# Will this change to a Trainium2 kernel pass its check?

The kernel runs 3 model parts in a row (nomic, lumina, bloom560) on the 8 cores of one Trainium2 chip. It is written with Tile and Bass and kept as a source tree under src/, which a build step joins into one file. The check builds it, runs it in the instruction-level simulator with the race detector on, and compares the outputs with a reference. The source before the change passes.

## The change

~~~diff
--- a/src/bloom/attend.py
+++ b/src/bloom/attend.py
@@ -26,22 +26,31 @@
     k.stream.release(wv, done)
     yield
     k.t["b_vn"] = k.free[1] = act.do([done], nc.scalar.copy, k.at("b_vn")[:], acc)
-def softmax(k, scored):
-    nc, pe, dve, act = k.nc, k.pe, k.dve, k.act
-    s, sn = k.bank(2)[0:32, :], k.bank(0)[0:32, 0:1]
+def scores(k, scored):
+    nc, pe, dve = k.nc, k.pe, k.dve
+    turned, sn = k.bank(2)[:, 0:128].rearrange("p (j b h) -> p j b h", j=4, h=2), k.bank(0)[0:32, 0:1]
     pe.wait(k.t["b_q"], k.free[2], k.free[0])
     for b in range(16):
-        lhsT = k.at("b_qbd")[:, 32 * b : 32 * b + 32]
-        nc.tensor.matmul(s, lhsT, k.at("b_kT")[:, b, :, :], start=b == 0, stop=b == 15)
-        inst = nc.tensor.matmul(sn, lhsT, k.at("b_kn")[:, b : b + 1], start=b == 0, stop=b == 15)
-        if b in (5, 10):
+        for j in range(4):
+            nc.tensor.matmul(turned[:, j, b, :], k.at("b_kT")[:, b, j, :], k.at("b_qbd")[:, 34 * b : 34 * b + 2], start=True, stop=True)
+        inst = nc.tensor.matmul(sn, k.at("b_qbd")[:, 32 * b : 32 * b + 32], k.at("b_kn")[:, b : b + 1], start=b == 0, stop=b == 15)
+        if b == 7:
             yield
     done = pe.tick(inst)
     scored(done)
     yield
+    copied = dve.do([done], nc.vector.tensor_copy, k.at("b_sT")[:], k.bank(2)[:, 0:128])
+    yield
+    pe.wait(copied, k.t["b_ident"])
+    for j in range(4):
+        inst = nc.tensor.transpose(k.bank(2)[0:32, 128 * j : 128 * j + 128], k.at("b_sT")[:, 32 * j : 32 * j + 32], k.at("b_ident")[:])
+    k.t["b_s"] = pe.tick(inst)
+    yield
+def softmax(k):
+    nc, dve, act = k.nc, k.dve, k.act
     sc, pn = k.at("b_sc"), k.at("b_pn")
-    dve.do([done, k.t["b_bias"]], nc.vector.scalar_tensor_tensor, sc[:, 0:512], s, 0.125, k.at("b_bias")[:], MUL, ADD)
-    k.free[2] = k.free[0] = done = dve.do([], nc.vector.tensor_scalar, sc[:, 512:513], sn, 0.125, None, MUL)
+    dve.do([k.t["b_s"], k.t["b_bias"]], nc.vector.scalar_tensor_tensor, sc[:, 0:512], k.bank(2)[0:32, :], 0.125, k.at("b_bias")[:], MUL, ADD)
+    k.free[2] = k.free[0] = done = dve.do([], nc.vector.tensor_scalar, sc[:, 512:513], k.bank(0)[0:32, 0:1], 0.125, None, MUL)
     yield
     done = dve.do([done], nc.vector.tensor_reduce, k.at("b_negm")[:], sc[:], X, MAX, negate=True)
     done = act.do([done], nc.scalar.activation, sc[:], sc[:], EXP, bias=k.at("b_negm")[:], accum_out=k.at("b_sum")[:])
@@ -82,6 +91,7 @@
     yield
     yield from norm(k, k.at("b_x"), k.at("b_x"), ready, "g_a", "b_a")
     yield from project(k)
-    yield from softmax(k, scored)
+    yield from scores(k, scored)
+    yield from softmax(k)
     yield from mix(k)
 
--- a/src/bloom/plan.py
+++ b/src/bloom/plan.py
@@ -9,7 +9,7 @@
     return pack(
         at, ("b_bias", (32, 512), F32), ("b_qbd", (128, 512), BF), ("b_sel", (2, 32), BF), ("b_slope", (2, 1), BF), ("b_neg", (32, 1), F32), ("b_bv", (1, 128), BF),
         ("b_part0", f, BF), ("b_x16", f, BF), ("b_x", f, BF), ("b_c", f, F32), ("b_sq", f, BF), ("b_ln", (128, 16), F32), ("b_r", (128, 16), F32), ("b_t", f, F32),
-        ("b_hT", f, BF), ("b_hT2", (128, KB, 16, 2), BF), ("b_kn", (128, 16), BF), ("b_vn", (32, 128), BF), ("b_sc", (32, 513), F32),
+        ("b_hT", f, BF), ("b_hT2", (128, KB, 16, 2), BF), ("b_kn", (128, 16), BF), ("b_vn", (32, 128), BF), ("b_sT", (128, 128), F32), ("b_ident", (128, 128), F32), ("b_sc", (32, 513), F32),
         ("b_pn", (32, 513), BF), ("b_negm", (32, 1), F32), ("b_sum", (32, 1), F32), ("b_rec", (32, 1), F32), ("b_last", (32, 1), F32), ("b_diag", (32, 32), BF),
         ("b_pT", (128, 4, 32), BF), ("b_half", (128, 16), F32), ("b_mix", (128, 16), BF), ("b_x1", f, F32), ("b_xb", f, BF),
         ("b_pre", (128, 4, 16), F32), ("b_cube", (128, 4, 16), F32), ("b_tanh", (128, 4, 16), F32), ("b_hid", (128, 4, 16), BF), ("b_part", (128, 128), BF),
--- a/src/bloom/setup.py
+++ b/src/bloom/setup.py
@@ -9,6 +9,7 @@
     nc, pool, bias = k.nc, k.pool, k.at("b_bias")
     k.t["b_dist"] = pool.do([pool.now], nc.gpsimd.iota, bias[:].rearrange("p (j n) -> p j n", j=4), [[-1, 4], [-4, 128]], base=S, channel_multiplier=0, allow_small_or_imprecise_dtypes=True)
     k.t["b_zero"] = pool.do([pool.now], nc.gpsimd.memset, k.at("b_qbd")[:], 0.0)
+    k.t["b_ident"] = pool.do([pool.now], nc.gpsimd.tensor_copy, k.at("b_ident")[:], k.ident)
 def run(k, bank):
     nc, pe, dve = k.nc, k.pe, k.dve
     bias, sel, neg = k.at("b_bias"), k.at("b_sel"), k.at("b_neg")
~~~

## Review

The diff adds two tiles, b_sT and b_ident, in src/bloom/plan.py ahead of b_sc, and rewrites the score step in src/bloom/attend.py. First question: at which base address does src/bloom/plan.py start packing, and which tiles follow the two new ones?

~~~text
$ cat -n src/bloom/plan.py | sed -n '1,40p'
1	from src.bloom.config import KB
2	from src.common.arena import pack
3	from src.common.names import BF, F32
4	from src.common.stream import matrix
5	def persist(values, keys):
6	    return {**pack(values, ("b_vv", (128, 16, 2, 4, 64), BF)), **pack(keys, ("b_kT", (128, 16, 4, 128), BF))}
7	def work(at):
8	    f = (128, KB, 16)
9	    return pack(
10	        at, ("b_bias", (32, 512), F32), ("b_qbd", (128, 512), BF), ("b_sel", (2, 32), BF), ("b_slope", (2, 1), BF), ("b_neg", (32, 1), F32), ("b_bv", (1, 128), BF),
11	        ("b_part0", f, BF), ("b_x16", f, BF), ("b_x", f, BF), ("b_c", f, F32), ("b_sq", f, BF), ("b_ln", (128, 16), F32), ("b_r", (128, 16), F32), ("b_t", f, F32),
12	        ("b_hT", f, BF), ("b_hT2", (128, KB, 16, 2), BF), ("b_kn", (128, 16), BF), ("b_vn", (32, 128), BF), ("b_sc", (32, 513), F32),
13	        ("b_pn", (32, 513), BF), ("b_negm", (32, 1), F32), ("b_sum", (32, 1), F32), ("b_rec", (32, 1), F32), ("b_last", (32, 1), F32), ("b_diag", (32, 32), BF),
14	        ("b_pT", (128, 4, 32), BF), ("b_half", (128, 16), F32), ("b_mix", (128, 16), BF), ("b_x1", f, F32), ("b_xb", f, BF),
15	        ("b_pre", (128, 4, 16), F32), ("b_cube", (128, 4, 16), F32), ("b_tanh", (128, 4, 16), F32), ("b_hid", (128, 4, 16), BF), ("b_part", (128, 128), BF),
16	        ("b_total", f, F32), ("b_yT", f, BF), ("b_y2", (16, 1024), BF),
17	    )
18	def loads_keys(ins):
19	    keys = ins["bloom560_k_past"]
20	    return [("b_k", (128, 8, 256), [((0, 0), keys[b : b + 4].rearrange("b h (p j) e -> p (b h) (j e)", j=4))]) for b in range(0, 16, 4)]
21	def loads(ins):
22	    i = lambda n: ins["bloom560_" + n]
23	    qk = ("b_qk", (128, 8, 256), [(0, i("w_q")), (128, i("w_k"))])
24	    return [qk, ("b_v", (128, 8, 128), [(0, i("w_v"))])] + matrix("b_o", i("w_o"), 8, 256) + matrix("b_up", i("w_up"), 8, 256) + matrix("b_down", i("w_down"), 4, 512)
~~~

The diff splits softmax in src/bloom/attend.py into scores and softmax with other yields and reuses bank 2. Question: which waits, bank releases and yields surround the score step in the unchanged file, and where is b_qbd filled?

~~~text
$ cat -n src/bloom/attend.py | sed -n '1,80p'
1	from src.bloom import first
2	from src.bloom.norm import norm
3	from src.common.names import ADD, BF, EXP, MAX, MUL, X
4	def project(k):
5	    nc, pe, dve, act, hT = k.nc, k.pe, k.dve, k.act, k.t["b_hT"]
6	    wide = dve.do([hT], nc.vector.tensor_copy, k.at("b_hT2")[:], k.at("b_hT")[:].unsqueeze(3).to_broadcast([128, 8, 16, 2]))
7	    qk, wv = k.stream.take("b_qk"), k.stream.take("b_v")
8	    acc = k.bank(0)[:, 0:32].rearrange("p (n t) -> p n t", n=2)
9	    pe.wait(hT, k.free[0])
10	    for n in range(2):
11	        for b in range(8):
12	            inst = nc.tensor.matmul(acc[:, n, :], qk[:, b, n * 128 : n * 128 + 128], k.at("b_hT")[:, b, :], start=b == 0, stop=b == 7)
13	    done = pe.tick(inst)
14	    k.stream.release(qk, done)
15	    q = acc[:, 0, :]
16	    for h in range(2):
17	        rows = slice(64 * h, 64 * h + 64)
18	        dve.do([done, k.t["b_zero"]], nc.vector.tensor_scalar, k.at("b_qbd")[rows, h::34], q[rows, :], k.vec("bloom560_b_q")[rows, :], None, ADD)
19	    k.t["b_q"] = k.free[0] = dve.do([], nc.vector.tensor_scalar, k.at("b_kn")[:], acc[:, 1, :], k.vec("bloom560_b_k"), None, ADD)
20	    yield
21	    acc = k.bank(1)[0:32, 0:128]
22	    pe.do([k.free[1], k.t["b_small"], wide], nc.tensor.matmul, acc, k.ones[0:1, 0:32], k.at("b_bv")[:], start=True, stop=False)
23	    for b in range(8):
24	        inst = nc.tensor.matmul(acc, k.at("b_hT2")[:, b, :, :].rearrange("p t h -> p (t h)"), wv[:, b, :], start=False, stop=b == 7)
25	    done = pe.tick(inst)
26	    k.stream.release(wv, done)
27	    yield
28	    k.t["b_vn"] = k.free[1] = act.do([done], nc.scalar.copy, k.at("b_vn")[:], acc)
29	def softmax(k, scored):
30	    nc, pe, dve, act = k.nc, k.pe, k.dve, k.act
31	    s, sn = k.bank(2)[0:32, :], k.bank(0)[0:32, 0:1]
32	    pe.wait(k.t["b_q"], k.free[2], k.free[0])
33	    for b in range(16):
34	        lhsT = k.at("b_qbd")[:, 32 * b : 32 * b + 32]
35	        nc.tensor.matmul(s, lhsT, k.at("b_kT")[:, b, :, :], start=b == 0, stop=b == 15)
36	        inst = nc.tensor.matmul(sn, lhsT, k.at("b_kn")[:, b : b + 1], start=b == 0, stop=b == 15)
37	        if b in (5, 10):
38	            yield
39	    done = pe.tick(inst)
40	    scored(done)
41	    yield
42	    sc, pn = k.at("b_sc"), k.at("b_pn")
43	    dve.do([done, k.t["b_bias"]], nc.vector.scalar_tensor_tensor, sc[:, 0:512], s, 0.125, k.at("b_bias")[:], MUL, ADD)
44	    k.free[2] = k.free[0] = done = dve.do([], nc.vector.tensor_scalar, sc[:, 512:513], sn, 0.125, None, MUL)
45	    yield
46	    done = dve.do([done], nc.vector.tensor_reduce, k.at("b_negm")[:], sc[:], X, MAX, negate=True)
47	    done = act.do([done], nc.scalar.activation, sc[:], sc[:], EXP, bias=k.at("b_negm")[:], accum_out=k.at("b_sum")[:])
48	    yield
49	    yield
50	    done = dve.do([done], nc.vector.reciprocal, k.at("b_rec")[:], k.at("b_sum")[:])
51	    k.t["b_pn"] = dve.do([done], nc.vector.tensor_scalar, pn[:], sc[:], k.at("b_rec")[:], None, MUL)
52	    yield
53	def mix(k):
54	    nc, pe, dve, act = k.nc, k.pe, k.dve, k.act
55	    pn, pT = k.at("b_pn"), k.at("b_pT")
56	    tp = k.bank(0, BF)[:, 0:128].rearrange("p (j r) -> p j r", j=4)
57	    pe.wait(k.t["b_pn"], k.free[0])
58	    for j in range(4):
59	        inst = nc.tensor.transpose(tp[:, j, :], pn[:, 128 * j : 128 * j + 128], k.ident[0:32, 0:32])
60	    k.free[0] = turned = act.do([pe.tick(inst)], nc.scalar.copy, pT[:], tp)
61	    last = dve.do([k.t["b_pn"]], nc.vector.tensor_copy, k.at("b_last")[:], pn[:, 512:513])
62	    diag = dve.do([last], nc.vector.tensor_scalar, k.at("b_diag")[:], k.ident[0:32, 0:32], k.at("b_last")[:], None, MUL)
63	    yield
64	    o = k.bank(1)[:, 0:64].rearrange("p (b c) -> p b c", b=16)
65	    pe.do([diag, k.t["b_vn"], k.free[1]], nc.tensor.matmul, o[:, :, 0::3], k.at("b_vn")[:], k.at("b_diag")[:].rearrange("p (b h) -> p b h", h=2), start=True, stop=False, skip_group_check=True)
66	    pe.wait(turned, k.t["b_vv"])
67	    for b in range(16):
68	        for h in range(2):
69	            for j in (0, 2):
70	                values = k.at("b_vv")[:, b, h, j : j + 2, :].rearrange("p j e -> p (j e)")
71	                inst = nc.tensor.matmul(o[:, b, 2 * h : 2 * h + 2], values, pT[:, j : j + 2, 2 * b + h], start=False, stop=(b, h, j) == (15, 1, 2), skip_group_check=True)
72	        if b % 4 == 3 and b < 15:
73	            yield
74	    done, half = pe.tick(inst), k.at("b_half")
75	    lower, upper = slice(0, 64), slice(64, 128)
76	    for h, to, other in ((0, lower, upper), (1, upper, lower)):
77	        moved = dve.do([done], nc.vector.tensor_copy, half[to, :], o[other, :, 2 * h + 1 - h])
78	    for h, rows in enumerate((lower, upper)):
79	        k.free[1] = k.t["b_mix"] = dve.do([moved], nc.vector.tensor_tensor, k.at("b_mix")[rows, :], o[rows, :, 2 * h + h], half[rows, :], ADD)
80	def steps(k, scored):
~~~

The lines show the tile order, but the base is the argument at of work, not set in src/bloom/plan.py; b_qbd is filled at src/bloom/attend.py line 18 after b_zero. From pack and work: where are the arenas laid out, and where are b_zero and setup started?

~~~text
$ grep -rnE 'pack\(|work\(|persist\(|b_zero|b_dist|b_bias|"b_s"|b_ident|\bscored|setup\.|bloom\.(steps|setup|plan|attend|first)' src
src/bloom/setup.py:9:    nc, pool, bias = k.nc, k.pool, k.at("b_bias")
src/bloom/setup.py:10:    k.t["b_dist"] = pool.do([pool.now], nc.gpsimd.iota, bias[:].rearrange("p (j n) -> p j n", j=4), [[-1, 4], [-4, 128]], base=S, channel_multiplier=0, allow_small_or_imprecise_dtypes=True)
src/bloom/setup.py:11:    k.t["b_zero"] = pool.do([pool.now], nc.gpsimd.memset, k.at("b_qbd")[:], 0.0)
src/bloom/setup.py:14:    bias, sel, neg = k.at("b_bias"), k.at("b_sel"), k.at("b_neg")
src/bloom/setup.py:19:    k.t["b_bias"] = dve.do([done, k.t["b_dist"]], nc.vector.tensor_scalar, bias[:], bias[:], neg[:], None, MUL)
src/bloom/plan.py:5:def persist(values, keys):
src/bloom/plan.py:6:    return {**pack(values, ("b_vv", (128, 16, 2, 4, 64), BF)), **pack(keys, ("b_kT", (128, 16, 4, 128), BF))}
src/bloom/plan.py:7:def work(at):
src/bloom/plan.py:9:    return pack(
src/bloom/plan.py:10:        at, ("b_bias", (32, 512), F32), ("b_qbd", (128, 512), BF), ("b_sel", (2, 32), BF), ("b_slope", (2, 1), BF), ("b_neg", (32, 1), F32), ("b_bv", (1, 128), BF),
src/bloom/attend.py:18:        dve.do([done, k.t["b_zero"]], nc.vector.tensor_scalar, k.at("b_qbd")[rows, h::34], q[rows, :], k.vec("bloom560_b_q")[rows, :], None, ADD)
src/bloom/attend.py:29:def softmax(k, scored):
src/bloom/attend.py:40:    scored(done)
src/bloom/attend.py:43:    dve.do([done, k.t["b_bias"]], nc.vector.scalar_tensor_tensor, sc[:, 0:512], s, 0.125, k.at("b_bias")[:], MUL, ADD)
src/bloom/attend.py:80:def steps(k, scored):
src/bloom/attend.py:85:    yield from softmax(k, scored)
src/schedule.py:59:        setup.load(k)
src/schedule.py:60:        setup.constants(k)
src/schedule.py:104:    bloom = after(5, b_attend.steps(k, lambda scored: k.stream.open(BEHIND_SCORES, scored)))
src/common/arena.py:11:def pack(at, *rows):
src/common/plan.py:10:    const = pack(0, ("ident", (128, 128), BF), ("ones", (128, 128), BF), ("rows", (128, 128), BF), ("table", (128, 128), F32), ("eps", (128, 3), F32))
src/common/plan.py:11:    kept = lumina.persist(end(const))
src/common/plan.py:14:    over = pack(end(kept), ("l_sum0", received[0], BF), ("l_sum4", received[4], BF), ("l_rows0", (PARTS[0][1], 1536), BF))
src/common/plan.py:15:    recv1 = pack(end(folded), ("l_zsA", (128, 8, 384), BF), ("l_zsB", (128, 8, 384), BF), ("n_recv", (96, 8, 160), BF))
src/common/plan.py:16:    recv2 = pack(
src/common/plan.py:20:    heads = pack(
src/common/plan.py:24:    ring = pack(SLAB - SLOTS * 4096, *((f"ring{i}", (128, 2048), BF) for i in range(SLOTS)))
src/common/plan.py:26:    first = nomic.work(end(heads))
src/common/plan.py:28:    second = lumina.work(heads["qT"].at, end(heads))
src/common/plan.py:29:    low = bloom.persist(second["l_pT1"].end, ring[f"ring{TURNED.start}"].at)
src/common/plan.py:30:    third = bloom.work(low["b_vv"].end)
src/common/plan.py:31:    sum1 = pack(end(low), ("l_sum1", received[1], BF))
src/common/plan.py:32:    h = pack(ring[f"ring{KEPT.stop}"].at, ("l_recvA", (128, 8, 128), BF), ("l_recvB", (128, 8, 64), BF), *((f"l_h2_{q}", shape, BF) for q, shape in received.items()))
src/nomic/plan.py:5:def work(at):
src/nomic/plan.py:6:    keep = pack(at, ("n_own", (80, 2, 768), BF), ("n_ownT", (128, KB, OWN), BF))
src/nomic/plan.py:7:    front = pack(
src/nomic/plan.py:11:    attn = pack(end(keep), ("n_mix", (128, QT, 192), BF), ("n_send", (96, 8, OWN), BF), ("n_pT0", (128, KT, 384), BF), ("n_pT1", (128, KT, 384), BF))
src/nomic/plan.py:12:    tail = pack(
src/nomic/attend.py:6:    finish = lambda item, mixed: pack(k, range(*item[1:]), mixed) if item[0] == HEADS - 1 else None
src/nomic/attend.py:8:def pack(k, tiles, ready):
(53 lines in all)
~~~

The arenas are laid out in src/common/plan.py, with bloom.work placed at line 30 after b_vv, and setup.constants is called at src/schedule.py line 60. From line 30 of that plan: which other groups overlap the bloom work area, and is there a limit at its end?

~~~text
$ cat -n src/common/plan.py | sed -n '1,60p'
1	from src.bloom import plan as bloom
2	from src.common.arena import SLAB, Buffer, end, pack
3	from src.common.names import BF, F32
4	from src.lumina import plan as lumina
5	from src.lumina.config import KB, PARTS
6	from src.nomic import plan as nomic
7	SLOTS, KEPT, ONCE, TURNED = 28, range(10, 21), range(4), range(4, 8)
8	BEHIND_OPROJ, BEHIND_SCORES, BEHIND_H2 = range(28, 29), range(29, 33), range(33, 34)
9	def whole():
10	    const = pack(0, ("ident", (128, 128), BF), ("ones", (128, 128), BF), ("rows", (128, 128), BF), ("table", (128, 128), F32), ("eps", (128, 3), F32))
11	    kept = lumina.persist(end(const))
12	    folded = lumina.folded(end(kept))
13	    received = {q: (128, 8, KB * n) for q, (_, n) in enumerate(PARTS)}
14	    over = pack(end(kept), ("l_sum0", received[0], BF), ("l_sum4", received[4], BF), ("l_rows0", (PARTS[0][1], 1536), BF))
15	    recv1 = pack(end(folded), ("l_zsA", (128, 8, 384), BF), ("l_zsB", (128, 8, 384), BF), ("n_recv", (96, 8, 160), BF))
16	    recv2 = pack(
17	        end(folded), *((n, (128, 8, 128), BF) for n in ("b_x16s", "b_px", "b_parts")), ("b_every", (128, 8, 16), BF), ("l_mixA", (128, 8, 128), BF), ("l_mixB", (128, 8, 64), BF),
18	        *((f"l_rows{q}", (PARTS[q][1], 1536), BF) for q in (2, 3)),
19	    )
20	    heads = pack(
21	        max(end(recv1), end(recv2)), ("qT", (128, 3, 1024), BF), ("kT", (128, 3, 1280), BF), ("v", (128, 10, 3, 65), BF),
22	        *((f"{n}{i}", s, t) for i in range(2) for n, s, t in (("part", (128, 4, 3), F32), ("negm", (128, 4), BF), ("recip", (128, 4), F32))),
23	    )
24	    ring = pack(SLAB - SLOTS * 4096, *((f"ring{i}", (128, 2048), BF) for i in range(SLOTS)))
25	    down = lumina.sums(ring["ring0"].at)
26	    first = nomic.work(end(heads))
27	    tabs = lumina.tables(end(first))
28	    second = lumina.work(heads["qT"].at, end(heads))
29	    low = bloom.persist(second["l_pT1"].end, ring[f"ring{TURNED.start}"].at)
30	    third = bloom.work(low["b_vv"].end)
31	    sum1 = pack(end(low), ("l_sum1", received[1], BF))
32	    h = pack(ring[f"ring{KEPT.stop}"].at, ("l_recvA", (128, 8, 128), BF), ("l_recvB", (128, 8, 64), BF), *((f"l_h2_{q}", shape, BF) for q, shape in received.items()))
33	    late_slots = {
34	        f"ring{i}": Buffer(at + 4096 * j, [128, 2048], BF)
35	        for at, slots in ((down["l_part1"].end, BEHIND_OPROJ), (low["b_kT"].at, BEHIND_SCORES), (h["l_h2_2"].at, BEHIND_H2))
36	        for j, i in enumerate(slots)
37	    }
38	    assert late_slots["ring28"].end == ring[f"ring{ONCE.stop - 1}"].end and end(second) <= low["b_vv"].end and end(third) <= ring["ring0"].at
39	    assert low["b_kT"].end == ring[f"ring{TURNED.stop - 1}"].end == late_slots["ring32"].end
40	    n_w = {"n_w": Buffer(folded["l_w"].at, [128, 3, 6, 192], BF)}
41	    rows = {f"l_rows{q}": Buffer({**over, **recv2}[n].at, [PARTS[q][1], 1536], BF) for q, n in ((1, "l_mixA"), (4, "l_rows0"))}
42	    late = {f"l_sum{q}": Buffer(h[n].at, list(received[q]), BF) for q, n in ((2, "l_h2_1"), (3, "l_recvA"))}
43	    assert late["l_sum3"].end <= h["l_h2_1"].at and late["l_sum2"].end <= h["l_h2_2"].at
44	    assert end(over) <= end(folded) and end(tabs) <= ring["ring0"].at and end(h) <= SLAB
45	    assert end(sum1) <= ring[f"ring{KEPT.start}"].at, f"{end(sum1)} past slot {KEPT.start} at {ring[f'ring{KEPT.start}'].at}"
46	    parts = [const, kept, folded, over, recv1, recv2, heads, first, tabs, second, down, low, third, sum1, ring, h, late, late_slots, n_w, rows]
47	    out = {name: b for part in parts for name, b in part.items()}
48	    assert sum(map(len, parts)) == len(out), "two buffers of one name"
49	    return out
50	def loads(ins):
51	    n_o, n_ffn = nomic.loads(ins)
52	    l_qkv, l_o, l_ffn = lumina.loads(ins)
53	    return lumina.loads_mod(ins) + n_o + n_ffn[:18] + l_qkv + n_ffn[18:] + bloom.loads_keys(ins), l_o + l_ffn + bloom.loads(ins), "b_k"
~~~

That same list puts setup.constants at src/schedule.py line 60 and bloom's steps at line 104. From these two lines: what has been waited for when pool.now is taken, what runs interleaved with bloom's steps, and on which events does the stream open?

~~~text
$ cat -n src/schedule.py | sed -n '40,119p'
40	        heads.clear_max(k)
41	        l_inputs.tables(k)
42	        warm(k, 7, 6)
43	        oproj.run(k)
44	        ffn.run(k)
45	        z.run(k)
46	    ex.send("zA", k.at("l_zA")[:].rearrange("p b c -> p (b c)"))
47	    with section(k, "nomic_rows"):
48	        fold.split_bias(k)
49	        output.run(k)
50	    ex.send("zB", k.at("l_zB")[:].rearrange("p b c -> p (b c)"))
51	    with section(k, "bloom_keys"):
52	        cache.keys(k, 0)
53	    store_own_y0(k)
54	def lumina(k, ex):
55	    with section(k, "lumina_attention", k.dve):
56	        attention = l_attend.attention(k)
57	        l_qkv.run(k, lambda: k.stream.go("b_qk", k.pe.now), attention)
58	        k.section.finish(k.pool, [k.at(n) for n in ("l_zsA", "l_zsB", "l_w")], k.pe.now)
59	        setup.load(k)
60	        setup.constants(k)
61	        cache.load_values(k)
62	        attention.run()
63	    ex.send_to_first("y0", k.at("n_y0")[:].rearrange("p h c -> p (h c)"), lambda: store_y0(k, ex))
64	    ex.next_group()
65	    ex.send("mixA", k.at("l_mixA")[:])
66	    ex.send("mixB", k.at("l_mixB")[:])
67	    with section(k, "lumina_oproj"):
68	        l_oproj.run(k)
69	    for q in range(len(PARTS)):
70	        with section(k, f"lumina_h{q}"):
71	            l_oproj.part(k, q)
72	        if q < 2:
73	            send_h(k, ex, q)
74	    ex.send("x16", k.at("b_x16")[:].rearrange("p b t -> p (b t)"))
75	    with section(k, "lumina_wait"):
76	        k.nc.scalar.preload_act_table_set(k.EXP_TANH)
77	        k.stream.open(BEHIND_OPROJ, k.pe.now)
78	        warm(k, 4, 24)
79	def send_h(k, ex, q):
80	    ex.send(f"h2_{q}", k.at(f"l_h{q}")[:].rearrange("p b j -> p (b j)"))
81	def after(n, side):
82	    for _ in range(n):
83	        yield
84	    yield from side
85	def advance(side, n):
86	    for _ in range(n):
87	        next(side, None)
88	def once(n, call):
89	    for _ in range(n):
90	        yield
91	    call()
92	def both(*sides):
93	    while [side for side in sides if next(side, side) is not side]:
94	        yield
95	def lumina_ffn_and_bloom(k, ex):
96	    with section(k, "lumina_ffn0", k.act):
97	        l_ffn.take(k)
98	        l_ffn.hidden(k, 0, once(1, lambda: k.stream.go(None, k.pe.now)))
99	        l_ffn.down(k, 0, iter(()))
100	        k.section.finish(k.pool, [k.at("b_part0")], k.t["b_part0"])
101	    ex.send("b_part0", k.at("b_part0")[:].rearrange("p b t -> p (b t)"))
102	    ex.send("sum0", l_ffn.part(k, 0))
103	    send_h(k, ex, 2)
104	    bloom = after(5, b_attend.steps(k, lambda scored: k.stream.open(BEHIND_SCORES, scored)))
105	    ffn_part(k, 1, bloom, after(7, l_ffn.rows(k, 0)))
106	    ex.send("sum1", l_ffn.part(k, 1))
107	    send_h(k, ex, 3)
108	    send_h(k, ex, 4)
109	    ex.next_group()
110	    ffn_part(k, 2, bloom, after(6, l_ffn.rows(k, 1)), behind=lambda: k.stream.open(BEHIND_H2, k.pe.now), drain=bloom, sent="b_mix")
111	    ex.send("b_mix", k.at("b_mix")[:])
112	    ex.send("sum2", l_ffn.part(k, 2))
113	    send_y1(k, ex, 0)
114	    send_y1(k, ex, 1)
115	    ffn_part(k, 3, iter(()), after(6, l_ffn.rows(k, 2)))
116	    ex.send("sum3", l_ffn.part(k, 3))
117	    send_y1(k, ex, 2)
118	    ffn_part(k, 4, iter(()))
119	    ex.send("sum4", l_ffn.part(k, 4))
~~~

The list also shows src/nomic/plan.py packing from its own work function, with tail at line 12, which src/common/plan.py line 26 places as first. From that line: how large are nomic's tiles, so that their bytes can be compared with bloom's?

~~~text
$ cat -n src/nomic/plan.py | sed -n '1,40p'
1	from src.common.arena import end, pack
2	from src.common.names import BF, F32
3	from src.common.stream import matrix
4	from src.nomic.config import FB, KB, KT, OWN, QT
5	def work(at):
6	    keep = pack(at, ("n_own", (80, 2, 768), BF), ("n_ownT", (128, KB, OWN), BF))
7	    front = pack(
8	        end(keep), ("n_cos", (128, KT, 32), BF), ("n_sin", (128, KT, 2, 32), BF), ("n_sinr", (128, KT, 32), BF), *((f"n_{n}{i}", (128, 6, 64), BF) for i in range(2) for n in ("raw", "rb", "rot")),
9	        ("n_xT", (128, KB, KT * 128), BF), ("n_x0", (128, 5, 768), BF), ("n_x1", (128, 5, 768), BF),
10	    )
11	    attn = pack(end(keep), ("n_mix", (128, QT, 192), BF), ("n_send", (96, 8, OWN), BF), ("n_pT0", (128, KT, 384), BF), ("n_pT1", (128, KT, 384), BF))
12	    tail = pack(
13	        attn["n_pT0"].at, ("n_res", (128, KB, OWN), F32), ("n_ln", (128, OWN), F32), ("n_r", (128, OWN), F32), ("n_y0T", (128, KB, OWN), BF),
14	        ("n_c", (128, KB, OWN), F32), ("n_sq", (128, KB, OWN), BF), ("n_xb", (128, KB, OWN), BF),
15	        ("n_hid", (128, FB, OWN), BF), *((f"n_{n}{i}", (128, 3, OWN), F32) for i in range(2) for n in ("tanh", "silu")),
16	        ("n_y0", (80, 2, 768), BF),
17	    )
18	    return {**keep, **front, **attn, **tail}
19	def loads(ins):
20	    ffn = []
21	    for c in range(3):
22	        for n in ("gate", "up"):
23	            ffn += matrix(f"n_{n}", ins[f"nomic_w_{n}"][:, c * 1024 : c * 1024 + 1024], 2, 1024)
24	    return matrix("n_o", ins["nomic_w_o"], 8, 256, 96), ffn + matrix("n_down", ins["nomic_w_down"], 8, 256)
~~~

The plan lines bound the arena with an assert at line 38 and place nomic's work at end(heads) and bloom's after l_pT1 of lumina.work; setup.constants precedes the y0 send, which reads n_y0. From src/common/plan.py line 28: where does lumina.work put l_pT1?

~~~text
$ cat -n src/lumina/plan.py | sed -n '1,60p'
1	from src.common.arena import pack
2	from src.common.names import BF, F32
3	from src.common.stream import matrix
4	from src.lumina.config import D, KB, KT, MOST, OWN, PARTS
5	def persist(at):
6	    return pack(
7	        at, ("l_cond", (128, 2, 12), F32), ("l_c12", (128, 12), BF), ("l_own", (128, 9), F32), ("l_mod", (128, 8, 9), F32), ("l_scale", (128, 2, 12), F32),
8	        ("l_shift", (128, 12), BF), ("l_xT", (128, 6, OWN), BF), ("l_ln", (128, OWN), F32), ("l_r", (128, OWN), F32),
9	    )
10	def folded(at):
11	    return pack(at, ("l_w", (128, 6, 576), BF), ("l_wt", (128, 576), F32), ("l_bias", (128, 576), BF), ("l_ones", (128, 128), BF))
12	def tables(at):
13	    return pack(at, ("l_cos", (128, KT, 32), BF), ("l_sin", (128, KT, 32), BF), ("l_gain", (128, 2, 64), BF), ("l_tabs", (128, 2, 2, KT, 64), BF))
14	def work(heads, at):
15	    front = pack(
16	        at, ("l_c6", (128, 6, OWN), F32), ("l_sq6", (128, 6, OWN), BF), ("l_zA", (128, 3, OWN), BF), ("l_zB", (128, 3, OWN), BF),
17	        *((f"l_{n}{i}", s, t) for i in range(2) for n, s, t in (
18	            ("raw", (128, 6, 64), BF), ("ra", (128, 6, 64), BF), ("rb", (128, 6, 64), BF),
19	            ("sqh", (128, 6, 64), BF), ("ss", (128, 6), F32), ("lnh", (128, 6), F32), ("rs", (128, 6), F32))),
20	        *((f"l_rot{i}", (128, 6, 64), BF) for i in range(3)),
21	    )
22	    attn = pack(at, ("l_pT0", (128, KT, 512), BF), ("l_pT1", (128, KT, 512), BF))
23	    tail = pack(
24	        heads, ("l_res", (128, KB, OWN), F32), *((f"l_h{q}", (128, KB, n), BF) for q, (_, n) in enumerate(PARTS)), ("l_c", (128, KB, OWN), F32),
25	        *((f"l_{n}{i}", (128, 256), F32) for i in range(2) for n in ("tanh", "silu")), *((f"l_hid{i}", (128, 4, 256), BF) for i in range(2)),
26	    )
27	    over = {**pack(tail["l_tanh0"].at, ("l_mT", (128, KB, OWN), BF), ("l_sq", (128, KB, OWN), BF)), **pack(tail["l_h0"].at, ("l_xb", (128, KB, OWN), BF))}
28	    assert tail["l_hid1"].end <= attn["l_pT1"].end and tail["l_res"].end <= at
29	    last = pack(tail["l_c"].at, *((f"l_{n}{i}", (128, KB, MOST), t) for n, t in (("y", F32), ("yT", BF)) for i in range(2)))
30	    sums = pack(tail["l_hid1"].end, ("l_s", (128, 4, KB * MOST), F32))
31	    return {**front, **attn, **tail, **over, **last, **sums}
32	def sums(at):
33	    return pack(at, *((f"l_part{i}", (128, 8 * KB * MOST), BF) for i in range(2)))
34	def loads_mod(ins):
35	    w = ins["lumina_w_mod"]
36	    return [("l_wmod", (128, 4, 384), [(0, w[u * 512 : u * 512 + 512, c * 384 : c * 384 + 384])]) for c in range(3) for u in range(3)]
37	def loads(ins):
38	    qkv = []
39	    for u in range(4):
40	        rows = slice(u * 384, u * 384 + 384)
41	        qkv.append(("l_qkv", (128, 3, 576), [(192 * i, ins[f"lumina_w_{n}"][rows, :]) for i, n in enumerate("kqv")]))
42	    ffn = [unit for n in ("gate", "up", "down") for unit in matrix(f"l_{n}", ins[f"lumina_w_{n}"], 4, 512)]
43	    return qkv, loads_o(ins["lumina_w_o"]), ffn
44	def loads_o(w):
45	    out = []
46	    for c in range(0, D, 512):
47	        for u in range(2):
48	            out.append(("l_o", (128, 4, 512), [((0, 0), w[768 * u : 768 * u + 768, c : c + 512].rearrange("(k q) c -> q k c", q=192)[0:128])]))
49	        pairs = w[:, c : c + 512].rearrange("(m two q) c -> two q m c", two=2, q=192)
50	        out.append(("l_o", (128, 4, 512), [((64 * two, 0), pairs[two, 128:192]) for two in range(2)]))
51	    return out
~~~

Those lines put l_pT1 second after end(heads), so bloom's base depends on KT; nomic's n_y0 depends on OWN, QT, KB and FB, and the start of l_cos also on nomic's KT. From the config imports and pack: what are these constants, how does pack align, and who writes and reads n_y0, l_tabs and l_cos?

~~~text
$ grep -rnE '^(D|OWN|KB|FB|KT|QT|SLAB|ALIGN|S|PARTS|MOST|L|T|[A-Z]+, [A-Z, ]+) *= |n_y0"|l_tabs|l_cos|l_sin|at \+|align|% |// 4|self\.end|def end|def send_to_first|def next_group|def finish|def now|pool\.now' src
src/bloom/config.py:16:B, D, FF, S = 16, 1024, 4096, 512
src/bloom/config.py:17:KB = D // 128
src/bloom/setup.py:10:    k.t["b_dist"] = pool.do([pool.now], nc.gpsimd.iota, bias[:].rearrange("p (j n) -> p j n", j=4), [[-1, 4], [-4, 128]], base=S, channel_multiplier=0, allow_small_or_imprecise_dtypes=True)
src/bloom/setup.py:11:    k.t["b_zero"] = pool.do([pool.now], nc.gpsimd.memset, k.at("b_qbd")[:], 0.0)
src/bloom/ffn.py:18:        if u % 2 and u + 1 < units:
src/bloom/cache.py:10:        if b % 4 == 0:
src/bloom/cache.py:12:        at = bank + b % 4
src/bloom/cache.py:17:                inst = nc.tensor.matmul(ps[64 * h : 64 * h + 64, j, :], unit[:, b % 4 * 2 + h, 64 * j : 64 * j + 64], k.ident, start=True, stop=True)
src/bloom/cache.py:19:        if b % 4 == 3:
src/bloom/cache.py:21:        lane, copy = (k.dve, nc.vector.tensor_copy) if b % 2 else (k.act, nc.scalar.copy)
src/bloom/attend.py:72:        if b % 4 == 3 and b < 15:
src/schedule.py:63:    ex.send_to_first("y0", k.at("n_y0")[:].rearrange("p h c -> p (h c)"), lambda: store_y0(k, ex))
src/schedule.py:165:    out, y0 = k.outs[0], k.at("n_y0")
src/common/norm.py:51:        return k.pool.do([moved, k.pool.now], k.nc.gpsimd.tensor_tensor, self.r, self.ln, k.at("eps")[:, 2:3].to_broadcast([128, self.width]), POW)
src/common/section.py:13:    def finish(self, lane, tensors, *tickets):
src/common/section.py:21:        lane.wait(k.pe.now, k.act.now, k.dve.now, k.pool.now)
src/common/arena.py:2:SLAB = 212_736
src/common/arena.py:10:        self.end = at + (n + 31) // 32 * 32
src/common/arena.py:18:def end(plan):
src/common/arena.py:32:        ap = self.psum[i // 2][:, i % 2 * 512 : (i % 2 + n) * 512]
src/common/names.py:4:ADD, SUB, MUL, MAX, POW = (getattr(mybir.AluOpType, n) for n in ("add", "subtract", "mult", "max", "pow"))
src/common/names.py:6:EXP, LN, TANH, SQUARE, COPY, IDENT = (getattr(mybir.ActivationFunctionType, n) for n in ("Exp", "Ln", "Tanh", "Square", "Copy", "Identity"))
src/common/lanes.py:19:    def now(self):
src/common/swiglu.py:11:        k, nc, i = self.k, self.k.nc, f // self.group % 2
src/common/swiglu.py:19:                if c % weights.cc == 0:
src/common/swiglu.py:26:                    inst = project(k, ps[j][:, n, :], weights, c % weights.cc, lambda b: self.x[:, b, :], self.nk)
src/common/swiglu.py:27:                if (c + 128) % weights.cc == 0:
src/common/attn.py:18:        part, negm = self.b["part"][i % 2], self.b["negm"][i % 2]
src/common/attn.py:22:                bank = self.s_turn % 3
src/common/attn.py:29:        dve.wait(dve.now, self.negm_free.get(i % 2))
src/common/attn.py:34:        bank = 3 + self.t_turn % 3
src/common/attn.py:38:            done = pe.tick(self.nc.tensor.matmul(self.bank(bank)[64:65, (t - t0) * 128 : (t - t0) * 128 + 128], self.b["negm"][i % 2][:, t - t0 : t - t0 + 1], self.k.ident, start=True, stop=True))
src/common/attn.py:39:        self.negm_free[i % 2] = done
src/common/attn.py:46:        bank = 3 + self.t_turn % 3
src/common/attn.py:50:        act.wait(done, self.pt_free.get(i % 2) if b == 0 else None)
src/common/attn.py:51:        self.exped[i] = self.free[bank] = act.tick(self.nc.scalar.activation(self.b["pT"][i % 2][:, b, 0:w], self.bank(bank)[:, 0:w], EXP, scale=0.125))
src/common/attn.py:55:        bank = 6 + i % 2
src/common/attn.py:60:                inst = self.nc.tensor.matmul(out[:, t, :], self.b["pT"][i % 2][:, b, t * 128 : t * 128 + 128], self.b["v"][:, b, h, :], start=b == 0, stop=b == self.kt - 1)
src/common/attn.py:62:                self.pt_free[i % 2] = done = pe.tick(inst)
src/common/attn.py:64:        recip = self.b["recip"][i % 2]
(127 lines in all)
~~~

The forty lines gave 32-byte alignment in src/common/arena.py line 10 and n_y0 named at src/schedule.py lines 63 and 165, but not the nomic constants or the table readers. With a narrower pattern from src/nomic/plan.py line 4: what are QT, KT, OWN, FB, and which lines touch n_y0 or the l_ tables?

~~~text
$ grep -rnE '^[A-Z, ]*\b(QT|KT|OWN|FB|PARTS)\b[A-Z, ]* = |n_y0|store_own_y0|store_y0|"l_(tabs|cos|sin|gain)"|def (send|send_to_first|next_group)\b|"n_own"|"n_send"' src
src/schedule.py:34:    ex.send("n_mix", k.at("n_send")[:])
src/schedule.py:53:    store_own_y0(k)
src/schedule.py:63:    ex.send_to_first("y0", k.at("n_y0")[:].rearrange("p h c -> p (h c)"), lambda: store_y0(k, ex))
src/schedule.py:164:def store_own_y0(k):
src/schedule.py:165:    out, y0 = k.outs[0], k.at("n_y0")
src/schedule.py:169:def store_y0(k, ex):
src/common/exchange.py:19:    def next_group(self):
src/common/exchange.py:25:    def send(self, name, src):
src/common/exchange.py:30:    def send_to_first(self, name, src, store=None):
src/nomic/config.py:9:FB = FF // 128
src/nomic/config.py:11:QT, KT = 5, 10
src/nomic/config.py:13:OWN = 160
src/nomic/output.py:5:    y0T, y0 = k.at("n_y0T"), k.at("n_y0")
src/nomic/output.py:9:        pe.wait(*k.t["n_y0T"].values(), k.free[b])
src/nomic/inputs.py:27:    own, sem = k.at("n_own"), Load(k.tc, "n_own")
src/nomic/inputs.py:30:        k.t["n_own"] = sem.tick(nc.sync.dma_start(own[64:80, i, :], x[bass.ds(pid * 16 + 128 * i, 16), :]))
src/nomic/plan.py:6:    keep = pack(at, ("n_own", (80, 2, 768), BF), ("n_ownT", (128, KB, OWN), BF))
src/nomic/plan.py:11:    attn = pack(end(keep), ("n_mix", (128, QT, 192), BF), ("n_send", (96, 8, OWN), BF), ("n_pT0", (128, KT, 384), BF), ("n_pT1", (128, KT, 384), BF))
src/nomic/plan.py:13:        attn["n_pT0"].at, ("n_res", (128, KB, OWN), F32), ("n_ln", (128, OWN), F32), ("n_r", (128, OWN), F32), ("n_y0T", (128, KB, OWN), BF),
src/nomic/plan.py:16:        ("n_y0", (80, 2, 768), BF),
src/nomic/ffn.py:41:    k.t["n_y0T"] = norm.apply(norm.rstd(), k.vec("nomic_g_m"), k.vec("nomic_b_m"), k.at("n_y0T"))
src/nomic/attend.py:10:    send = k.at("n_send")[:].rearrange("p s (u j) -> p u s j", u=2)
src/nomic/qkv.py:51:    own, ownT = k.at("n_own"), k.at("n_ownT")
src/nomic/qkv.py:55:        pe.wait(k.t["n_own"], k.free[b])
src/lumina/config.py:14:FB = 4
src/lumina/config.py:16:QT = KT = 8
src/lumina/config.py:18:OWN = 128
src/lumina/config.py:19:PARTS = ((0, 16), (16, 32), (48, 32), (80, 32), (112, 16))
src/lumina/inputs.py:11:        k.t["l_tab"] = sem.tick(nc.sync.dma_start(k.at("l_gain")[:, i, :], k.ins[f"lumina_g_{name}n"][:].partition_broadcast(128)))
src/lumina/inputs.py:16:        gain = k.at("l_gain")[:, i, :].rearrange("p (i two) -> p two i", two=2)
src/lumina/inputs.py:17:        cos, sin = (k.at("l_tabs")[:, n, i].rearrange("p t (two i) -> p t two i", two=2) for n in range(2))
src/lumina/inputs.py:20:            dve.tick(nc.vector.tensor_tensor(cos[:, :, two, :], k.at("l_cos")[:], own, MUL))
src/lumina/inputs.py:21:            k.t["l_tabs"] = dve.tick(nc.vector.scalar_tensor_tensor(sin[:, :, two, :], k.at("l_sin")[:], 1.0 if two else -1.0, other, MUL, MUL))
src/lumina/plan.py:13:    return pack(at, ("l_cos", (128, KT, 32), BF), ("l_sin", (128, KT, 32), BF), ("l_gain", (128, 2, 64), BF), ("l_tabs", (128, 2, 2, KT, 64), BF))
src/lumina/qkv.py:41:    cos, sin = (k.at("l_tabs")[:, n, :, t, :].unsqueeze(1).to_broadcast([128, 3, 2, 64]) for n in range(2))
src/lumina/z.py:8:    y0T, xT = view(k.at("n_y0T")[:])[:, :, :, 0:64], k.at("l_xT")
src/lumina/z.py:11:        norm.add(b, y0T[:, b], k.t["n_y0T"][b])
src/lumina/z.py:13:            done = dve.do([k.t["n_y0T"][i] for i in range(b - 2, b + 1)], nc.vector.tensor_copy, view(xT[:, b - 2 : b + 1, :]), y0T[:, b - 2 : b + 1])
~~~

QT 5 and OWN 160 put n_y0 at 39552 to 42624 past end(heads), with KB 6 and FB 24 taken from loads; b_ident falls at 39968 to 40480 (lumina: KT 8), overlapping it, while l_cos starts at 42880 (nomic: KT 10). From src/common/exchange.py line 30: when does send_to_first read its source?

~~~text
$ cat -n src/common/exchange.py | sed -n '1,75p'
1	from contextlib import ExitStack
2	from concourse.libnrt import PhysicalAddress, get_dma_mask_from_physical, logical_to_physical_core_id
3	from concourse.mybir import EngineType
4	CORES = 8
5	ARMS = 256
6	ALL = [list(range(CORES))]
7	GATHER, SCATTER = ("R p c -> S p R c", "repeat"), ("R p s f -> s p R f", "rearrange")
8	FIRST = ("to core 0", None)
9	GROUPS = (
10	    {"mod": ("l_mod", GATHER), "n_mix": ("n_recv", SCATTER), "zA": ("l_zsA", GATHER), "zB": ("l_zsB", GATHER), "y0": ("y0_rows", FIRST)},
11	    {"mixA": ("l_recvA", SCATTER), "mixB": ("l_recvB", SCATTER), "x16": ("b_x16s", GATHER), **{f"h2_{q}": (f"l_h2_{q}", GATHER) for q in range(5)},
12	     "b_part0": ("b_px", GATHER), **{f"sum{q}": (f"l_sum{q}", SCATTER) for q in range(2)}},
13	    {"b_mix": ("b_every", GATHER), "b_parts": ("b_parts", GATHER), **{f"sum{q}": (f"l_sum{q}", SCATTER) for q in range(2, 5)},
14	     **{f"y1_{q}": (f"y1_rows{q}", FIRST) for q in range(5)}},
15	)
16	class Exchange:
17	    def __init__(self, k, dram):
18	        self.k, self.dram, self.stack, self.group = k, dram, ExitStack(), -1
19	    def next_group(self):
20	        self.stack.close()
21	        self.group += 1
22	        self.transfers = GROUPS[self.group]
23	        self.outs = {name: self.dram[buf][:, :] if buf in self.dram else self.k.at(buf)[:] for name, (buf, _) in self.transfers.items()}
24	        self.cc = self.stack.enter_context(self.k.tc.collective(replica_groups=ALL, shared_outs=list(self.outs.values()), sems=len(self.outs)))
25	    def send(self, name, src):
26	        pattern, form = self.transfers[name][1]
27	        out, sem = self._out_and_sem(name)
28	        inc = self.cc.remote_dma_broadcast_einops(out, src, remote_sem=sem, **{form: pattern})
29	        self.cc.wait_inc(sem, inc, acquire=[out])
30	    def send_to_first(self, name, src, store=None):
31	        (out, sem), n = self._out_and_sem(name), src.shape[0]
32	        for arm in self.k.tc.SwitchCoreId([EngineType.Pool, EngineType.SP], n=ARMS):
33	            rank = arm.logical % CORES
34	            if rank == 0:
35	                self.cc.wait_inc(sem, sum(_mask(arm, r).bit_count() for r in range(1, CORES)), acquire=[out])
36	                if store:
37	                    store()
38	            else:
39	                to = _address(arm, 0)
40	                self.cc.remote_dma(out[n * rank : n * rank + n, 0 : src.shape[1]], src, remote_sem=sem, pid=to.pnc, routing_id=to.rid, dma_engine_mask=_mask(arm, rank))
41	    def _out_and_sem(self, name):
42	        return self.outs[name], self.cc.sems[list(self.transfers).index(name)]
43	    def close(self):
44	        self.stack.close()
45	def _physical(arm, rank):
46	    return logical_to_physical_core_id(arm.logical - arm.logical % CORES + rank, int(arm) // 128)
47	def _address(arm, rank):
48	    return PhysicalAddress.from_phys(_physical(arm, rank))
49	def _mask(arm, rank):
50	    return get_dma_mask_from_physical(_physical(arm, rank), _physical(arm, 0))
~~~

On cores other than 0, send_to_first reads its source with remote_dma at src/common/exchange.py line 40, which src/schedule.py line 63 reaches after setup.constants. From k.at and store_own_y0: are the buffers views of one slab, how does store_own_y0 read n_y0, and which lines write n_y0?

~~~text
$ grep -rnE '\by0\b[\[:.,]|\by0\)|def at\(|slab|SLAB|class (Buffer|Arena|Memory)|def store_|def section|release_|\.acquire|acquire\(|own_y0|y0_rows|y0_own|outs\[0\]|"b_ident"|def constants|def load\b|def do\(' src
grep: Unmatched [, [^, [:, [., or [=
~~~

That pattern had an unmatched bracket, so whether the buffers are views of one slab, how store_own_y0 reads n_y0 and who writes it are all unanswered. From src/schedule.py line 164 and k.at: which lines allocate the slab, use y0, or handle the tensors of section.finish?

~~~text
$ grep -rnE 'nc\..*y0\b|y0, |y0_rows|def at\b|slab|SLAB|sbuf|class Buffer|class Arena|lane\.wait|tensors|tile_release|tc\.release|alloc_|tc\.section|SwitchCoreId|pid == 0|If\(' src
src/schedule.py:5:from src.common.arena import SLAB
src/schedule.py:167:        k.nc.scalar.dma_start(out[256 + 512 * h : 320 + 512 * h, :], y0[0:64, h, :])
src/schedule.py:168:        k.nc.scalar.dma_start(out[128 * h : 128 * h + 16, :], y0[64:80, h, :])
src/schedule.py:176:    base = (nc.sbuf_base + 31) // 32 * 32
src/schedule.py:177:    shapes = {"y0_rows": (640, 1536), **{f"y1_rows{q}": (8 * n, 1600) for q, (_, n) in enumerate(PARTS)}}
src/schedule.py:179:    with nc.sbuf_tensor("slab", [128, SLAB // 2], BF), tc.manual_schedule():
src/common/section.py:5:    def mark(self, lane, tensors):
src/common/section.py:7:            self.k.marks[lane.name] = self.k.tc.alloc_semaphore(f"mark_{lane.name}")
src/common/section.py:11:        self.done[sem, self.counts[sem]] = [t[:] for t in tensors]
src/common/section.py:12:        self.listed |= {t.name for t in tensors}
src/common/section.py:13:    def finish(self, lane, tensors, *tickets):
src/common/section.py:14:        lane.wait(*tickets)
src/common/section.py:15:        self.mark(lane, tensors)
src/common/section.py:21:        lane.wait(k.pe.now, k.act.now, k.dve.now, k.pool.now)
src/common/section.py:24:        s.mark(lane, [t for t in (*k.arena.tensors.values(), *k.arena.psum) if t.name in used])
src/common/arena.py:2:SLAB = 212_736
src/common/arena.py:4:class Buffer:
src/common/arena.py:16:    assert at <= SLAB, f"{name} ends at {at}"
src/common/arena.py:20:class Arena:
src/common/arena.py:23:        self.tensors = {}
src/common/arena.py:24:        self.psum = [nc.alloc_psum_tensor(f"banks{i}", [128, 1024], F32) for i in range(0, 8, 2)]
src/common/arena.py:26:    def at(self, name):
src/common/arena.py:27:        if name not in self.tensors:
src/common/arena.py:29:            self.tensors[name] = self.nc.alloc_sbuf_tensor_at(name, b.shape, b.dtype, offset=self.base + b.at)
src/common/arena.py:30:        return self.tensors[name]
src/common/stream.py:57:            lane.wait(ticket)
src/common/stream.py:72:                lane.wait(self.ready[i])
src/common/lanes.py:4:        self.sem, self.count, self.seen = tc.alloc_semaphore(name), 0, {}
src/common/lanes.py:23:        self.sem, self.name, self.count = tc.alloc_semaphore(name), name, 0
src/common/plan.py:2:from src.common.arena import SLAB, Buffer, end, pack
src/common/plan.py:24:    ring = pack(SLAB - SLOTS * 4096, *((f"ring{i}", (128, 2048), BF) for i in range(SLOTS)))
src/common/plan.py:44:    assert end(over) <= end(folded) and end(tabs) <= ring["ring0"].at and end(h) <= SLAB
src/common/linear.py:7:    def at(self, b, col):
src/common/exchange.py:10:    {"mod": ("l_mod", GATHER), "n_mix": ("n_recv", SCATTER), "zA": ("l_zsA", GATHER), "zB": ("l_zsB", GATHER), "y0": ("y0_rows", FIRST)},
src/common/exchange.py:32:        for arm in self.k.tc.SwitchCoreId([EngineType.Pool, EngineType.SP], n=ARMS):
src/nomic/output.py:14:        lane.wait(done)
src/nomic/qkv.py:16:    lane.wait(done)
~~~

The result answered two questions: src/common/arena.py line 29 allocates each name at its own offset, and src/schedule.py lines 167-168 store n_y0 by DMA on nc.scalar. It did not show the writers of n_y0 in src/nomic/output.py, nor all of src/common/section.py. Open: does the overwrite of n_y0 surface as a bad read, a race or wrong values?

## Verdict

1. The change packs b_sT and b_ident before b_sc, and setup.constants now writes b_ident on Pool (src/schedule.py line 60).
2. Offsets past end(heads), rounded to 32 bytes. Bloom: l_pT1 ends at 2*8192 = 16384, b_vv (16384) ends at 32768, and the tiles through b_vn take 6688, so b_sT is 39456-39968 and b_ident 39968-40480. Nomic: n_pT0 at 3072+1920+1920+2560 = 9472; the tail before n_y0 takes 30080, so n_y0 is 39552-42624 (KB 6 and FB 24 taken from loads). b_ident overlaps n_y0. l_cos starts at 42880, clear of it.
3. Before, b_sc lay there, and softmax writes it only after the y0 send. b_bias and b_qbd, written early, end at 35840.
4. src/schedule.py line 63 sends n_y0 after line 60; on cores other than 0, remote_dma reads it (src/common/exchange.py line 40). The overlap is bytes 416-928 in each row.
5. The section's waits were seen only in part, so a race with this DMA or with the stores at src/schedule.py lines 167-168 stays open, as do wrong values. Separate tensors (src/common/arena.py line 29) make a read of another tensor's bytes likeliest.
6. The score algebra looks consistent: columns 34b and 34b+1 hold the two heads. Support for F32 transposes and the extra yield's effect on banks 0 and 2 and on the stream were not read and stay open, weighed lower.

Forecast: bad read.

## The check

~~~text
tile_stack_nomic_lumina_bloom560.py: 45 modules, 1828 lines
E   concourse.bass_interp.WorkerFailure: Worker process crashed during simulation: 2 (exit code 1), 3 (exit code 1), 4 (exit code 1), 5 (exit code 1), 6 (exit code 1), 7 (exit code 1), 8 (exit code 1)
E   Worker 2 raised RuntimeError: Attempt to read data for sbuf tensor timed_kernel/n_y0_2537 (id: 104) accessed memory that's potentially conflicting with
E     - timed_kernel/b_ident_3198 (debug: Some(OpDebugInfo(OpDebugInfoData { op_name: None, tensorizer_id: None, filename: Some("tile_stack_nomic_lumina_bloom560.py"), lineno: Some(39), bass_funcname: Some("common_arena__Arena.at"), kernel_name: Some("test_tile_stack_nomic_lumina_bloom560:timed_kernel"), 
E    [len(self.mem_ids) = 217]
E   caused by RuntimeError: in instruction I-3957: OpDebugInfo(OpDebugInfoData { op_name: None, tensorizer_id: None, filename: Some("tile_stack_nomic_lumina_bloom560.py"), lineno: Some(471), bass_funcname: Some("common_exchange__Exchange.send_to_first"), kernel_name: Some("test_tile_stack_nomic_lumina_bloom560:timed_kernel"), 
E   (The other workers' errors are in this exception's `raised`, and on stderr.)
1 failed
~~~

## Finding the cause

The run answered the question: remote_dma in send_to_first read n_y0 where b_ident had last been written. The cure is a place for b_ident clear of n_y0 and the l_ tables. From pack in src/bloom/plan.py: how do pack and end compute the offsets that the asserts of src/common/plan.py use?

~~~text
$ cat -n src/common/arena.py | sed -n '1,40p'
1	from src.common.names import BF, F32
2	SLAB = 212_736
3	BYTES = {BF: 2, F32: 4}
4	class Buffer:
5	    def __init__(self, at, shape, dtype):
6	        self.at, self.shape, self.dtype = at, shape, dtype
7	        n = BYTES[dtype]
8	        for s in shape[1:]:
9	            n *= s
10	        self.end = at + (n + 31) // 32 * 32
11	def pack(at, *rows):
12	    out = {}
13	    for name, shape, dtype in rows:
14	        out[name] = Buffer(at, list(shape), dtype)
15	        at = out[name].end
16	    assert at <= SLAB, f"{name} ends at {at}"
17	    return out
18	def end(plan):
19	    return max(b.end for b in plan.values())
20	class Arena:
21	    def __init__(self, nc, base, plan):
22	        self.nc, self.base, self.plan = nc, base, plan
23	        self.tensors = {}
24	        self.psum = [nc.alloc_psum_tensor(f"banks{i}", [128, 1024], F32) for i in range(0, 8, 2)]
25	        self.bank_free = [None] * 8
26	    def at(self, name):
27	        if name not in self.tensors:
28	            b = self.plan[name]
29	            self.tensors[name] = self.nc.alloc_sbuf_tensor_at(name, b.shape, b.dtype, offset=self.base + b.at)
30	        return self.tensors[name]
31	    def bank(self, i, dtype=F32, n=1):
32	        ap = self.psum[i // 2][:, i % 2 * 512 : (i % 2 + n) * 512]
33	        return ap if dtype == F32 else ap.bitcast(dtype)
~~~

pack rounds each end up to 32 bytes, and end takes the largest, so moving b_ident after b_y2 leaves end(third) as the built one. Still open from the diff are bank 2 and transposes: which lines of src use these banks, the transposes and the ticket free?

~~~text
$ grep -rnE 'k\.bank\([0-9]|free\[[0-9]\]|nc\.tensor\.transpose|k\.ident =|def ident|self\.ident' src
src/bloom/first.py:9:    total = k.bank(0)[:, 0:128]
src/bloom/first.py:10:    k.pe.wait(k.free[0])
src/bloom/first.py:14:    k.free[0] = done = dve.do([k.pe.tick(inst)], nc.vector.tensor_tensor, k.at("b_t")[:], total.rearrange("p (b t) -> p b t", b=KB), gate, MUL)
src/bloom/final.py:5:    total, ps = k.at("b_total"), k.bank(0)[:, 0:128]
src/bloom/final.py:6:    pe.wait(k.free[0])
src/bloom/final.py:11:    ps = k.bank(0, BF)[0:16, 0:1024]
src/bloom/final.py:14:        inst = nc.tensor.transpose(ps[:, b * 128 : b * 128 + 128], k.at("b_yT")[:, b, :], k.ident)
src/bloom/final.py:15:    k.free[0] = dve.do([pe.tick(inst)], nc.vector.tensor_copy, k.at("b_y2")[:], ps)
src/bloom/ffn.py:26:    k.free[0] = done = dve.do([done], nc.vector.tensor_tensor, x1[:], y, k.at("b_x")[:], ADD)
src/bloom/ffn.py:38:    k.free[1] = done = dve.do([done], nc.vector.tensor_tensor, pre, u, k.vec("bloom560_b_up").unsqueeze(2).to_broadcast([128, 4, 16]), ADD)
src/bloom/ffn.py:51:    k.free[0] = k.t["b_part"] = k.dve.do([done], k.nc.vector.tensor_copy, k.at("b_part")[:].rearrange("p (b t) -> p b t", b=KB), y)
src/bloom/attend.py:8:    acc = k.bank(0)[:, 0:32].rearrange("p (n t) -> p n t", n=2)
src/bloom/attend.py:9:    pe.wait(hT, k.free[0])
src/bloom/attend.py:19:    k.t["b_q"] = k.free[0] = dve.do([], nc.vector.tensor_scalar, k.at("b_kn")[:], acc[:, 1, :], k.vec("bloom560_b_k"), None, ADD)
src/bloom/attend.py:21:    acc = k.bank(1)[0:32, 0:128]
src/bloom/attend.py:22:    pe.do([k.free[1], k.t["b_small"], wide], nc.tensor.matmul, acc, k.ones[0:1, 0:32], k.at("b_bv")[:], start=True, stop=False)
src/bloom/attend.py:28:    k.t["b_vn"] = k.free[1] = act.do([done], nc.scalar.copy, k.at("b_vn")[:], acc)
src/bloom/attend.py:31:    turned, sn = k.bank(2)[:, 0:128].rearrange("p (j b h) -> p j b h", j=4, h=2), k.bank(0)[0:32, 0:1]
src/bloom/attend.py:32:    pe.wait(k.t["b_q"], k.free[2], k.free[0])
src/bloom/attend.py:42:    copied = dve.do([done], nc.vector.tensor_copy, k.at("b_sT")[:], k.bank(2)[:, 0:128])
src/bloom/attend.py:46:        inst = nc.tensor.transpose(k.bank(2)[0:32, 128 * j : 128 * j + 128], k.at("b_sT")[:, 32 * j : 32 * j + 32], k.at("b_ident")[:])
src/bloom/attend.py:52:    dve.do([k.t["b_s"], k.t["b_bias"]], nc.vector.scalar_tensor_tensor, sc[:, 0:512], k.bank(2)[0:32, :], 0.125, k.at("b_bias")[:], MUL, ADD)
src/bloom/attend.py:53:    k.free[2] = k.free[0] = done = dve.do([], nc.vector.tensor_scalar, sc[:, 512:513], k.bank(0)[0:32, 0:1], 0.125, None, MUL)
src/bloom/attend.py:65:    tp = k.bank(0, BF)[:, 0:128].rearrange("p (j r) -> p j r", j=4)
src/bloom/attend.py:66:    pe.wait(k.t["b_pn"], k.free[0])
src/bloom/attend.py:68:        inst = nc.tensor.transpose(tp[:, j, :], pn[:, 128 * j : 128 * j + 128], k.ident[0:32, 0:32])
src/bloom/attend.py:69:    k.free[0] = turned = act.do([pe.tick(inst)], nc.scalar.copy, pT[:], tp)
src/bloom/attend.py:73:    o = k.bank(1)[:, 0:64].rearrange("p (b c) -> p b c", b=16)
src/bloom/attend.py:74:    pe.do([diag, k.t["b_vn"], k.free[1]], nc.tensor.matmul, o[:, :, 0::3], k.at("b_vn")[:], k.at("b_diag")[:].rearrange("p (b h) -> p b h", h=2), start=True, stop=False, skip_group_check=True)
src/bloom/attend.py:88:        k.free[1] = k.t["b_mix"] = dve.do([moved], nc.vector.tensor_tensor, k.at("b_mix")[rows, :], o[rows, :, 2 * h + h], half[rows, :], ADD)
src/common/core.py:20:    def ident(self):
src/common/consts.py:33:    dve.wait(pe.tick(nc.tensor.transpose(ps, k.at("rows")[0:ROWS, :], k.ident[0:ROWS, 0:ROWS])))
src/common/heads.py:16:            inst = nc.tensor.transpose(ps[:, h, :], rot[:, 2 * h : 2 * h + 2, :].rearrange("p n e -> p (n e)"), k.ident)
src/common/heads.py:19:        nc.tensor.transpose(ps[:, 0, :], rot[:, 0:2, :].rearrange("p n e -> p (n e)"), k.ident)
src/common/heads.py:20:        inst = nc.tensor.transpose(ps[0:64, 1, :], rot[:, 2, :], k.ident)
src/nomic/output.py:11:            inst = nc.tensor.transpose(ps[:, i, :], y0T[:, i, 80 * h : 80 * h + 80], k.ident)
src/nomic/attend.py:17:            inst = nc.tensor.transpose(ps[:, u, :], k.at("n_mix")[:, t, u * 96 : u * 96 + 96], k.ident)
src/nomic/qkv.py:13:        inst = nc.tensor.transpose(ps[:, i, :], x[:, t % 5, i::KB], k.ident)
src/nomic/qkv.py:57:            inst = nc.tensor.transpose(ps[:, j, :], own[:, i, j * 128 : j * 128 + 128], k.ident[0:80, 0:80])
src/lumina/mod.py:6:    done = k.pe.do([k.t["cond"], k.t["const"], k.free[bank]], nc.tensor.transpose, cond, k.at("rows")[0:12, :], k.ident[0:12, 0:12])
(46 lines in all)
~~~

The lines of src/schedule.py from 95 to 119 interleave bloom's steps with ffn_part, whose body has not been printed, and scores adds one yield over the old softmax. From line 105: how does ffn_part advance and drain bloom, and what is sent after b_mix?

~~~text
$ cat -n src/schedule.py | sed -n '119,185p'
119	    ex.send("sum4", l_ffn.part(k, 4))
120	    bloom, rows = b_ffn.steps(k), {q: l_ffn.last_rows(k, q) for q in (3, 4)}
121	    with section(k, "lumina_tail", k.dve):
122	        k.nc.scalar.preload_act_table_set(k.EXP_LN)
123	        advance(bloom, 3)
124	        advance(rows[3], 1)
125	        advance(bloom, 1)
126	        advance(rows[3], 1)
127	        advance(bloom, 4)
128	        k.nc.scalar.preload_act_table_set(k.EXP_TANH)
129	        advance(bloom, 4)
130	        advance(rows[4], 1)
131	        advance(bloom, 1)
132	        k.section.finish(k.dve, [k.at("b_part")], k.t["b_part"])
133	        advance(rows[4], 1)
134	    send_y1(k, ex, 3)
135	    ex.send("b_parts", k.at("b_part")[:])
136	    send_y1(k, ex, 4)
137	    with section(k, "bloom_final"):
138	        final.run(k)
139	    k.nc.scalar.dma_start(k.outs[2][:, :], k.at("b_y2")[:])
140	def ffn_part(k, q, bloom, rows=iter(()), behind=None, drain=iter(()), sent=None):
141	    with section(k, f"lumina_ffn{q}", k.act):
142	        side = both(bloom, rows)
143	        l_ffn.hidden(k, q, side)
144	        if behind:
145	            behind()
146	        l_ffn.down(k, q, side)
147	        for _ in both(rows, drain):
148	            pass
149	        if sent:
150	            k.section.finish(k.pool, [k.at(sent)], k.t[sent])
151	def pieces(q):
152	    t0, n = PARTS[q]
153	    for h in range(2):
154	        a, b = max(t0, 64 * h), min(t0 + n, 64 * h + 64)
155	        if a < b:
156	            yield h, a - 64 * h, slice(a - t0, b - t0)
157	def send_y1(k, ex, q):
158	    y1, mine = k.outs[1][:, :].rearrange("(h r j) c -> h r j c", h=2, r=8), k.at(f"l_rows{q}")
159	    others = ex.outs[f"y1_{q}"].rearrange("(r j) c -> r j c", r=8)[1:, :, 0:1536]
160	    place = lambda h, j, rows: y1[h, :, j : j + rows.stop - rows.start, :]
161	    for h, j, rows in pieces(q):
162	        k.nc.scalar.dma_start(place(h, j, rows)[0], mine[rows, :])
163	    ex.send_to_first(f"y1_{q}", mine[:], lambda: [k.nc.sync.dma_start(place(h, j, rows)[1:], others[:, rows, :]) for h, j, rows in pieces(q)])
164	def store_own_y0(k):
165	    out, y0 = k.outs[0], k.at("n_y0")
166	    for h in range(2):
167	        k.nc.scalar.dma_start(out[256 + 512 * h : 320 + 512 * h, :], y0[0:64, h, :])
168	        k.nc.scalar.dma_start(out[128 * h : 128 * h + 16, :], y0[64:80, h, :])
169	def store_y0(k, ex):
170	    rows, out = ex.outs["y0"].rearrange("(r j) (h c) -> r j h c", r=8, h=2), k.outs[0]
171	    for h in range(2):
172	        k.nc.sync.dma_start(out[320 + 512 * h : 768 + 512 * h, :].rearrange("(r j) c -> r j c", r=7), rows[1:, 0:64, h, :])
173	        k.nc.sync.dma_start(out[128 * h + 16 : 128 * h + 128, :].rearrange("(r j) c -> r j c", r=7), rows[1:, 64:80, h, :])
174	def run(tc, ins, outs):
175	    nc = tc.nc
176	    base = (nc.sbuf_base + 31) // 32 * 32
177	    shapes = {"y0_rows": (640, 1536), **{f"y1_rows{q}": (8 * n, 1600) for q, (_, n) in enumerate(PARTS)}}
178	    dram = {name: nc.dram_tensor(name, list(shape), BF) for name, shape in shapes.items()}
179	    with nc.sbuf_tensor("slab", [128, SLAB // 2], BF), tc.manual_schedule():
180	        k = Core(tc, ins, outs, base, whole())
181	        k.stream.add(*loads(ins))
182	        k.stream.hold("l_o")
183	        ex = Exchange(k, dram)
184	        ex.next_group()
185	        nomic(k, ex)
~~~

src/schedule.py line 60 calls setup.constants, where the diff adds the Pool copy of k.ident into b_ident, and the error showed that copy running before the y0 send. From the hunk in src/bloom/setup.py: what else do load and constants write, and in which order?

~~~text
$ cat -n src/bloom/setup.py | sed -n '1,40p'
1	from src.bloom.config import S
2	from src.common.lanes import Load
3	from src.common.names import MUL
4	def load(k):
5	    sem = Load(k.tc, "b_small")
6	    sem.tick(k.nc.sync.dma_start(k.at("b_slope")[:], k.ins["bloom560_slope"][:].unsqueeze(1)))
7	    k.t["b_small"] = sem.tick(k.nc.sync.dma_start(k.at("b_bv")[:], k.ins["bloom560_b_v"][:].unsqueeze(0)))
8	def constants(k):
9	    nc, pool, bias = k.nc, k.pool, k.at("b_bias")
10	    k.t["b_dist"] = pool.do([pool.now], nc.gpsimd.iota, bias[:].rearrange("p (j n) -> p j n", j=4), [[-1, 4], [-4, 128]], base=S, channel_multiplier=0, allow_small_or_imprecise_dtypes=True)
11	    k.t["b_zero"] = pool.do([pool.now], nc.gpsimd.memset, k.at("b_qbd")[:], 0.0)
12	    k.t["b_ident"] = pool.do([pool.now], nc.gpsimd.tensor_copy, k.at("b_ident")[:], k.ident)
13	def run(k, bank):
14	    nc, pe, dve = k.nc, k.pe, k.dve
15	    bias, sel, neg = k.at("b_bias"), k.at("b_sel"), k.at("b_neg")
16	    picked = dve.do([k.t["const"]], nc.vector.tensor_copy, sel[:].rearrange("p (b h) -> p b h", b=16), k.ident[0:2, 0:2].unsqueeze(1).to_broadcast([2, 16, 2]))
17	    ps = k.bank(bank)[0:32, 0:1]
18	    done = pe.do([picked, k.t["b_small"], k.free[bank]], nc.tensor.matmul, ps, sel[:], k.at("b_slope")[:], start=True, stop=True)
19	    k.free[bank] = done = dve.do([done], nc.vector.tensor_scalar, neg[:], ps, -1.0, None, MUL)
20	    k.t["b_bias"] = dve.do([done, k.t["b_dist"]], nc.vector.tensor_scalar, bias[:], bias[:], neg[:], None, MUL)
~~~

The lines answered two questions: ffn_part drains bloom at src/schedule.py line 147 before b_mix is sent, and b_bias, b_qbd and b_ident follow one another on Pool. Bank uses through k.bank with other arguments were not listed in full. Does the check pass with b_ident placed last in bloom's work area?

The message names n_y0, read by send_to_first, and b_ident as the tensor that conflicts. n_y0 lies at 39552-42624 past end(heads); b_ident, packed after b_sT at src/bloom/plan.py line 12, lies at 39968-40480, inside it. setup.constants writes b_ident at src/bloom/setup.py line 12 (src/schedule.py line 60), and src/schedule.py line 63 sends n_y0 afterwards, so remote_dma at src/common/exchange.py line 40 finds another tensor's bytes on cores 1-7 (workers 2-8). The changed line of src/bloom/plan.py placed an early tile where, of bloom's tiles, only the late b_sc had lain. Placed after b_y2, b_ident lies at 48384-48896 (39968 plus 8416 for b_sc through b_y2), past n_y0 and past l_tabs, which ends at 44160+4096 = 48256; end(third) stays as built.

~~~diff
--- a/src/bloom/plan.py
+++ b/src/bloom/plan.py
@@ -9,11 +9,11 @@
     return pack(
         at, ("b_bias", (32, 512), F32), ("b_qbd", (128, 512), BF), ("b_sel", (2, 32), BF), ("b_slope", (2, 1), BF), ("b_neg", (32, 1), F32), ("b_bv", (1, 128), BF),
         ("b_part0", f, BF), ("b_x16", f, BF), ("b_x", f, BF), ("b_c", f, F32), ("b_sq", f, BF), ("b_ln", (128, 16), F32), ("b_r", (128, 16), F32), ("b_t", f, F32),
-        ("b_hT", f, BF), ("b_hT2", (128, KB, 16, 2), BF), ("b_kn", (128, 16), BF), ("b_vn", (32, 128), BF), ("b_sT", (128, 128), F32), ("b_ident", (128, 128), F32), ("b_sc", (32, 513), F32),
+        ("b_hT", f, BF), ("b_hT2", (128, KB, 16, 2), BF), ("b_kn", (128, 16), BF), ("b_vn", (32, 128), BF), ("b_sT", (128, 128), F32), ("b_sc", (32, 513), F32),
         ("b_pn", (32, 513), BF), ("b_negm", (32, 1), F32), ("b_sum", (32, 1), F32), ("b_rec", (32, 1), F32), ("b_last", (32, 1), F32), ("b_diag", (32, 32), BF),
         ("b_pT", (128, 4, 32), BF), ("b_half", (128, 16), F32), ("b_mix", (128, 16), BF), ("b_x1", f, F32), ("b_xb", f, BF),
         ("b_pre", (128, 4, 16), F32), ("b_cube", (128, 4, 16), F32), ("b_tanh", (128, 4, 16), F32), ("b_hid", (128, 4, 16), BF), ("b_part", (128, 128), BF),
-        ("b_total", f, F32), ("b_yT", f, BF), ("b_y2", (16, 1024), BF),
+        ("b_total", f, F32), ("b_yT", f, BF), ("b_y2", (16, 1024), BF), ("b_ident", (128, 128), F32),
     )
 def loads_keys(ins):
     keys = ins["bloom560_k_past"]
~~~

The build should accept the layout, since end(third) is unchanged, and the read of n_y0 by send_to_first should no longer meet b_ident. The check likely passes; the remaining doubt is the F32 transposes and the extra yield, whose effects were not read in full.

~~~text
tile_stack_nomic_lumina_bloom560.py: 45 modules, 1828 lines
Relative error of output 0 in the simulator: 3.199e-03
Relative error of output 1 in the simulator: 3.838e-03
Relative error of output 2 in the simulator: 6.015e-03
1 passed
~~~

The fix was run again with one part left out at a time (lines of the changed kernel):
- src/bloom/plan.py:12: needed; without it: E   AssertionError
- src/bloom/plan.py:16: needed; without it: E   KeyError: 'b_ident'

## Why

The change packed b_ident at 39968-40480 past end(heads) in src/bloom/plan.py, inside n_y0 at 39552-42624. setup.constants, called at src/schedule.py line 60, fills b_ident on Pool; line 63 then calls send_to_first, whose remote_dma reads n_y0 on cores other than 0. The failing run names this pair. The patch moved b_ident behind b_y2, to 48384-48896, which also shifted b_sc through b_y2 down by 512 bytes, and the check passed. b_sT still overlapped n_y0 in that version, but scores fills it in bloom's steps, created at line 104.

In these runs, a bloom tile filled in setup.constants failed when its bytes lay inside n_y0, still to be sent, and held when they lay clear of it, while b_sc, filled after that send, overlapped n_y0 in both versions that passed.

Read before the verdict: src/bloom/plan.py:1-40, src/bloom/attend.py:1-80, src/common/plan.py:1-60, src/schedule.py:40-119, src/nomic/plan.py:1-40, src/lumina/plan.py:1-60, src/common/exchange.py:1-75.
